# Will this change to a Trainium2 kernel pass its check?

The kernel runs 3 model parts in a row (opt350, modernb, gemma1b) on the 8 cores of one Trainium2 chip. It is written with Tile and Bass and kept as a source tree under src/, which a build step joins into one file. The check builds it, runs it in the instruction-level simulator with the race detector on, and compares the outputs with a reference. The source before the change passes.

## The change

~~~diff
--- a/src/common/colnorm.py
+++ b/src/common/colnorm.py
@@ -1,4 +1,6 @@
 from concourse import mybir
+from src.common.ahead import warm
+from src.common.power import power
 ALU = mybir.AluOpType
 Square = mybir.ActivationFunctionType.Square
 def sum_tiles(cx, bank, src, ready):
@@ -8,27 +10,13 @@
     for j in range(tiles):
         last = pe.eng.matmul(bank, lhsT=cx.ones[:], rhs=src[:, j, :], start=j == 0, stop=j == tiles - 1)
     return pe.tick(last)
-def sum_down(cx, cell, src, ones, ready):
-    pe = cx.pe
-    pe.see(*ready)
-    tiles = src.shape[1]
-    for j in range(tiles):
-        last = pe.eng.matmul(cell, lhsT=src[:, j, :], rhs=ones[:, 0:1], start=j == 0, stop=j == tiles - 1)
-    return pe.tick(last)
-def spread_power(cx, t, n, cell, wide, count, eps, ready):
-    pe, dve, pool = cx.pe, cx.dve, cx.pool
-    dve.see(*ready)
-    pool.see(dve.tick(dve.eng.tensor_scalar(t.ms[0:n, :], cell, 1.0 / count, eps, op0=ALU.mult, op1=ALU.add)))
-    dve.see(pool.tick(pool.eng.tensor_tensor(t.rstd[0:n, :], t.ms[0:n, :], cx.mhalf[0:n, 0:1], ALU.pow)))
-    mark = dve.tick(dve.eng.tensor_scalar_mul(t.diag[0:n, 0:n], cx.ident32[0:n, 0:n], t.rstd[0:n, 0:1]))
-    pe.see(mark)
-    return pe.tick(pe.eng.matmul(wide, lhsT=cx.ones32[0:n, :], rhs=t.diag[0:n, 0:n], start=True, stop=True))
 def norm_tiles(cx, t, out, v, gain, eps, bank, ready):
     act, dve = cx.act, cx.dve
     tiles, n = v.shape[1], v.shape[2]
     act.see(*ready)
     rounded = act.tick(act.eng.copy(t.vb[:], v))
     mark = sum_tiles(cx, bank[:, 0:n], t.vb[:], [rounded])
+    warm(cx, 2, cx.ring.peek(cx.pe))
     dve.see(rounded)
     dve.do(dve.eng.tensor_copy(t.c[:], v))
     dve.see(mark)
@@ -38,9 +26,8 @@
     squared = act.tick(act.eng.activation(t.sqb[:], t.c[:], Square))
     dve.see(c)
     dve.tick(dve.eng.tensor_tensor(t.cg[:], t.c[:], gain.unsqueeze(2).to_broadcast([128, tiles, n]), ALU.mult))
-    mark = sum_down(cx, bank[0:n, n:n + 1], t.sqb[:], cx.ones, [squared])
-    wide = bank[:, 2 * n:3 * n]
-    mark = spread_power(cx, t, n, bank[0:n, n:n + 1], wide, 128 * tiles, eps, [mark])
-    dve.see(mark)
-    return dve.tick(dve.eng.tensor_tensor(out, t.cg[:], wide.unsqueeze(1).to_broadcast([128, tiles, n]), ALU.mult))
+    mark = sum_tiles(cx, bank[:, n:2 * n], t.sqb[:], [squared])
+    warm(cx, 2, cx.ring.peek(cx.pe))
+    dve.see(power(cx, t.wide[:], bank[:, n:2 * n], 1.0 / (128 * tiles), eps, [mark]), dve.last())
+    return dve.tick(dve.eng.tensor_tensor(out, t.cg[:], t.wide[:].unsqueeze(1).to_broadcast([128, tiles, n]), ALU.mult))
 
--- a/src/common/consts.py
+++ b/src/common/consts.py
@@ -2,6 +2,7 @@
 from src.common.arena import BF, F32
 ALU = mybir.AluOpType
 OUT = -(2.0 ** 100)
+EPSILONS = (1e-5, 1e-6, 0.0)
 def place_consts(cx):
     m = cx.mem
     cx.ident = m.place("ident", "const", 0, [128, 128])
@@ -12,8 +13,8 @@
     cx.vrows = m.place("vrows", "const", 1664, [128, 128])
     cx.vcols = m.place("vcols", "const", 1920, [128, 128], F32)
     cx.spare = m.place("spare", "const", 7424, [1, 16], F32)
-    cx.mhalf = m.place("mhalf", "const", 9760, [128, 48], F32)
-    return [cx.ident, cx.ones, cx.ident32, cx.ones32, cx.odd, cx.vrows, cx.mhalf]
+    cx.mhalf = m.place("mhalf", "const", 9760, [128, 1], F32)
+    cx.eps = {eps: m.place(f"eps{i}", "const", 9792 + 32 * i, [128, 1], F32) for i, eps in enumerate(EPSILONS)}
 def diagonal(cx, t, rows, cols, step=1, first=0):
     pool = cx.pool
     pool.do(pool.eng.memset(t[:], 0.0))
@@ -25,6 +26,8 @@
     cx.marks["ident"] = diagonal(cx, cx.ident, 128, 128)
     cx.marks["ones"] = pool.tick(pool.eng.memset(cx.ones[:], 1.0))
     pool.tick(pool.eng.memset(cx.mhalf[:], -0.5))
+    for eps in EPSILONS:
+        cx.marks["eps"] = pool.tick(pool.eng.memset(cx.eps[eps][:], eps))
     cx.marks["odd"] = diagonal(cx, cx.odd, 96, 48, step=2, first=1)
 def build_consts32(cx):
     pool = cx.pool
--- a/src/common/exchange.py
+++ b/src/common/exchange.py
@@ -67,7 +67,7 @@
         here, read = cc.sems
         for arm in cx.tc.SwitchCoreId(POOL, n=512):
             me = arm.logical % 8
-            targets = [d for d in (1, 2, -1, -2) if 0 <= me - d < 8]
+            targets = [d for d in (2, 1, -1, -2) if 0 <= me - d < 8]
             far = [d for d in targets if (me - d) // 4 != me // 4]
             near = [d for d in targets if d not in far]
             for i, d in enumerate([*near[:2], *far, *near[2:]]):
--- a/src/common/norm.py
+++ b/src/common/norm.py
@@ -1,4 +1,5 @@
 from concourse import mybir
+from src.common.power import power
 ALU = mybir.AluOpType
 Identity = mybir.ActivationFunctionType.Identity
 class Stats:
@@ -9,16 +10,18 @@
         self.rows, m = rows, 6 * chunks
         self.pair, self.mean, self.var = s[:, m:m + 2], s[:, m:m + 1], s[:, m + 1:m + 2]
         self.rstd, self.off = s[:, m + 2:m + 3], s[:, m + 3:m + 4]
-def row_stats(cx, st, parts, eps):
-    dve, pool = cx.dve, cx.pool
+def row_stats(cx, st, parts, eps, off=False):
+    dve = cx.dve
     for c, (src, mark) in enumerate(parts):
         dve.see(mark)
         dve.tick(dve.eng.bn_stats(st.word[c], src))
     dve.see(dve.last())
-    dve.do(dve.eng.bn_aggr(st.pair, st.words))
-    pool.see(dve.tick(dve.eng.tensor_scalar_add(st.var, st.var, eps)))
-    rstd = pool.do(pool.eng.tensor_tensor(st.rstd, st.var, cx.mhalf[0:st.rows, 0:1], ALU.pow))
-    return rstd, pool.tick(pool.eng.tensor_scalar(st.off, st.mean, st.rstd, -1.0, op0=ALU.mult, op1=ALU.mult))
+    mark = dve.tick(dve.eng.bn_aggr(st.pair, st.words))
+    rstd = power(cx, st.rstd, st.var, 1.0, eps, [mark])
+    if not off:
+        return rstd, None
+    dve.see(rstd)
+    return rstd, dve.tick(dve.eng.tensor_scalar(st.off, st.mean, st.rstd, -1.0, op0=ALU.mult, op1=ALU.mult))
 def scale_rows(lane, cx, out, src, st, ready):
     lane.see(*ready)
     if lane is cx.act:
--- /dev/null
+++ b/src/common/power.py
@@ -0,0 +1,9 @@
+from concourse import mybir
+Ln = mybir.ActivationFunctionType.Ln
+Exp = mybir.ActivationFunctionType.Exp
+def power(cx, out, src, scale, eps, ready):
+    act = cx.act
+    act.see(cx.marks["eps"], *ready)
+    act.do(act.eng.activation(out, src, Ln, bias=cx.eps[eps][0:out.shape[0], :], scale=scale))
+    return act.tick(act.eng.activation(out, out, Exp, scale=-0.5))
+
--- a/src/common/rings.py
+++ b/src/common/rings.py
@@ -9,10 +9,12 @@
         self.turn = i + 1
         pe.see(*self.credit[i])
         return i, self.duos[i]
-    def peek(self, pe):
+    def next(self, pe):
         i = self.turn % len(self.duos)
         pe.see(*self.credit[i])
-        return self.duos[i]
+        return i, self.duos[i]
+    def peek(self, pe):
+        return self.next(pe)[1]
     def give(self, i, *marks):
         self.credit[i] = marks
 class Side:
--- a/src/gemma1b/cache.py
+++ b/src/gemma1b/cache.py
@@ -5,10 +5,10 @@
 ALU = mybir.AluOpType
 X = mybir.AxisListType.X
 TURNS = [(s, f, b) for s in range(OWN) for f in (0, 1) for b in range(BLK)]
-def turn_keys(cx, t, *lanes):
+def turn_keys(cx, t, *lanes, stay=False):
     pe, ring = cx.pe, cx.ring
     out = t.kT[:].rearrange("p s f b c -> p (s f b c)")
-    r, duo = ring.take(pe)
+    r, duo = ring.next(pe) if stay else ring.take(pe)
     ends = []
     for half, lane in enumerate(lanes):
         lo = t.turned_keys
--- a/src/gemma1b/heads.py
+++ b/src/gemma1b/heads.py
@@ -1,20 +1,15 @@
 from concourse import mybir
 from src.common.consts import column
 from src.common.matmul import standing
+from src.common.power import power
 from src.gemma1b.config import BLK, D, E, EPS, OWN, TOK
 ALU = mybir.AluOpType
 X = mybir.AxisListType.X
 Square = mybir.ActivationFunctionType.Square
 N = 6 * TOK
-def weights(cx, t):
-    pool = cx.pool
-    for i, (v, qk) in enumerate(((0.0, 1.0 / E), (1.0 / D, EPS / D), (EPS, EPS * EPS))):
-        pool.do(pool.eng.memset(t.parts6[0:N, i:i + 1], qk))
-        pool.do(pool.eng.memset(t.parts6[0:TOK, i:i + 1], v))
-    return pool.last()
 def project(cx, t, w, y1T, ready):
     pe, dve, ring = cx.pe, cx.dve, cx.ring
-    dve.see(t.weighted, *ready)
+    dve.see(*ready)
     gain = lambda lo, hi: t.gain[:, 0, lo:hi].unsqueeze(2).to_broadcast([128, hi - lo, TOK])
     dve.tick(dve.eng.tensor_tensor(t.xq[:, 0:6, :], y1T[:], gain(0, 6), ALU.mult))
     pe.see(dve.tick(dve.eng.tensor_tensor(t.xq[:, 6:9, :], y1T[:, 0:3, :], gain(6, 9), ALU.mult)))
@@ -27,56 +22,50 @@
     dve.tick(dve.eng.tensor_tensor(t.xsq[:, 0:6, :], y1T[:], y1T[:], ALU.mult))
     dve.do(dve.eng.tensor_tensor(t.xsq[:, 6:9, :], y1T[:, 0:3, :], y1T[:, 0:3, :], ALU.mult))
     dve.do(dve.eng.tensor_reduce(t.xsum[:], t.xsq[:].rearrange("p j c -> p c j"), X, ALU.add))
-    summed = dve.tick(dve.eng.tensor_copy(t.xsum6[:], t.xsum[:].unsqueeze(1).to_broadcast([128, 6, TOK])))
+    for heads, scale in ((slice(0, 1), 1.0), (slice(1, 6), EPS)):
+        n = heads.stop - heads.start
+        summed = dve.tick(dve.eng.tensor_scalar(t.xsum6[:, heads], t.xsum[:].unsqueeze(1).to_broadcast([128, n, TOK]), scale / D,
+                                                scale * EPS / 128, op0=ALU.mult, op1=ALU.add))
     return r, duo, full, summed
 def heads(cx, t, y1T, projected):
-    pe, act, dve, pool, ring = cx.pe, cx.act, cx.dve, cx.pool, cx.ring
+    pe, act, dve, ring = cx.pe, cx.act, cx.dve, cx.ring
     r, duo, full, summed = projected
     raw = duo[:, 0:2 * N].rearrange("p (h f c) -> p h f c", h=6, f=2)
+    s, cells = ring.take(pe)
+    pe.see(summed)
+    pe.eng.matmul(cells[:, 0:N], lhsT=cx.ones32[:], rhs=t.xsum6[:].rearrange("p h c -> p (h c)"), start=True, stop=False)
     act.see(full)
-    squared = act.tick(act.eng.activation(t.sq6[:], raw, Square))
+    squared = act.tick(act.eng.activation(t.sq6[:], raw[:, 1:6], Square, scale=E ** -0.5))
     by_core = lambda x: x.rearrange("p a (r c) -> p a r c", r=8)
     x = t.pack[:, :, 24:36].rearrange("p r (j c) -> p j r c", j=6)
-    read = act.tick(act.eng.copy(t.vraw[:], raw[:, 0]))
+    dve.see(squared)
+    with cx.nc.allow_low_precision(reason="only the result of the sum is bf16"):
+        part = dve.tick(dve.eng.tensor_reduce(t.part6[:], t.sq6[:].rearrange("p h f c -> p h c f"), X, ALU.add))
+    pe.see(part)
+    sums = pe.tick(pe.eng.matmul(cells[:, TOK:N], lhsT=cx.ones[:], rhs=t.part6[:].rearrange("p h c -> p (h c)"), start=False,
+                                 stop=True))
+    factor = power(cx, t.wide6[:].rearrange("p h c -> p (h c)"), cells[:, 0:N], 1.0, 0.0, [sums])
     copied = act.tick(act.eng.copy(x, by_core(y1T[:])))
-    s, cells = ring.take(pe)
-    pe.see(summed)
-    dve.see(pe.tick(pe.eng.matmul(cells[0:N, 0:1], lhsT=t.xsum6[:].rearrange("p h c -> p (h c)"), rhs=cx.ones32[:, 0:1],
-                                  start=True, stop=True)))
-    dve.tick(dve.eng.tensor_scalar(t.ms6[:], cells[0:N, 0:1], t.parts6[0:N, 1:2], t.parts6[0:N, 2:3], op0=ALU.mult, op1=ALU.add))
-    dve.see(squared)
-    part = dve.tick(dve.eng.tensor_reduce(t.part6[:], t.sq6[:].rearrange("p h f c -> p h c f"), X, ALU.add))
-    dve.see(read)
-    qk = raw[:, 1:6]
     gain = t.gqk[:].unsqueeze(3).to_broadcast([128, 5, 2, TOK])
-    dve.do(dve.eng.tensor_tensor(t.qk[:], qk, gain, ALU.mult))
-    pe.see(part)
-    sums = pe.tick(pe.eng.matmul(cells[0:N, 512:513], lhsT=t.part6[:].rearrange("p h c -> p (h c)"), rhs=cx.ones32[:, 0:1],
-                                 start=True, stop=True))
-    dve.see(sums)
-    pool.see(dve.tick(dve.eng.tensor_scalar(t.ms6[:], cells[0:N, 512:513], t.parts6[0:N, 0:1], t.ms6[:], op0=ALU.mult, op1=ALU.add)))
-    factor = pool.tick(pool.eng.tensor_tensor(t.rstd6[:], t.ms6[:], cx.mhalf[0:N, 0:1], ALU.pow))
+    dve.do(dve.eng.tensor_tensor(t.qk[:], raw[:, 1:6], gain, ALU.mult))
     dve.do(dve.eng.tensor_scalar_mul(t.turn[:], t.qk[:], column(cx, "gemma1b_sin")))
     cos = column(cx, "gemma1b_cos")
     dve.tick(dve.eng.scalar_tensor_tensor(t.turned[:, :, 0, :], t.qk[:, :, 0, :], cos, t.turn[:, :, 1, :],
                                           op0=ALU.mult, op1=ALU.subtract))
     dve.tick(dve.eng.scalar_tensor_tensor(t.turned[:, :, 1, :], t.qk[:, :, 1, :], cos, t.turn[:, :, 0, :],
                                           op0=ALU.mult, op1=ALU.add))
-    dve.see(factor)
-    pe.see(dve.tick(dve.eng.tensor_scalar_mul(t.diag6[:], cx.ident32[0:N, 0:N], t.rstd6[:, 0:1])))
-    dve.see(pe.tick(pe.eng.matmul(cells[:, 0:N], lhsT=cx.ones32[0:N, :], rhs=t.diag6[:], start=True, stop=True)))
-    wide = by_core(cells[:, 0:N].rearrange("p (h c) -> p h c", h=6))
+    dve.see(factor, dve.last())
+    wide = by_core(t.wide6[:])
     for f in (0, 1):
         out = t.pack[:, :, 8 * f:8 * f + 8].rearrange("p r (h c) -> p h r c", h=4)
         dve.tick(dve.eng.tensor_tensor(out, by_core(t.turned[:, 0:4, f, :]), wide[:, 1:5], ALU.mult))
     last = []
-    dve.see(copied)
-    for at, src, h in ((16, t.turned[:, 4, :, :], 5), (20, t.vraw, 0)):
+    for at, src, h in ((16, t.turned[:, 4, :, :], 5), (20, raw[:, 0], 0)):
         out = t.pack[:, :, at:at + 4].rearrange("p r (f c) -> p f r c", f=2)
-        factor = wide[:, h].unsqueeze(1).to_broadcast([128, 2, 8, OWN])
-        last.append(dve.tick(dve.eng.tensor_tensor(out, by_core(src[:]), factor, ALU.mult)))
-    ring.give(r, last[1], copied)
-    ring.give(s, last[1])
+        scale = wide[:, h].unsqueeze(1).to_broadcast([128, 2, 8, OWN])
+        last.append(dve.tick(dve.eng.tensor_tensor(out, by_core(src), scale, ALU.mult)))
+    ring.give(r, last[1], squared)
+    ring.give(s, factor)
     return last[1], copied
 def new_value(cx, t, v, ready):
     pe, act, ring = cx.pe, cx.act, cx.ring
--- a/src/gemma1b/layer.py
+++ b/src/gemma1b/layer.py
@@ -7,11 +7,9 @@
 from src.gemma1b.finish import finish, residual
 from src.gemma1b.heads import heads, new_value
 from src.gemma1b.heads import project as project_tokens
-from src.gemma1b.heads import weights as factor_weights
 from src.gemma1b.mlp import choose, down, hidden, shares
 from src.gemma1b.project import project
 from src.modernb import plan as modernb_plan
-Exp = mybir.ActivationFunctionType.Exp
 Gelu = mybir.ActivationFunctionType.Gelu_apprx_tanh
 def begin(cx, g):
     plan.load_gain(cx, g)
@@ -23,7 +21,7 @@
 def turn_waiting(cx, g):
     cache.turn_keys(cx, g, cx.dve)
 def turn_norming(cx, g):
-    for _ in range(4):
+    for _ in range(2):
         cache.turn_keys(cx, g, cx.act, cx.act)
 def key_weights(cx, g, m, t, sent):
     modernb_plan.load(cx, m, 3, [sent])
@@ -36,28 +34,28 @@
     modernb_plan.load(cx, m, 4, [sent])
     plan.mlp_load(cx, g, "wgate", [], OTHERS, WITH_MODERNB)
     g.w.update(cx.stream.run(plan.projections(cx, g, ("wk", "wq")), after=[t.down_free], who=ZERO))
+def turn_rest(cx, g, m):
+    for _ in range(2):
+        cache.turn_keys(cx, g, cx.dve, cx.act, stay=True)
     values(cx, g, 0, g.keys_turned)
     g.w["wo"] = cx.stream.load(*plan.rows(cx, "w_o", g.wo[:]), after=[m.kv_used])
 WITH_MODERNB = 2
 AHEAD = 5
 def mlp_weights(cx, g, m):
-    for who in (ZERO, OTHERS):
-        plan.mlp_load(cx, g, "wup", [m.up_free], who)
+    plan.mlp_load(cx, g, "wup", [m.up_free], OTHERS)
     plan.mlp_load(cx, g, "wdown", [m.picked], OTHERS, 0, AHEAD)
 def small(cx, g):
     cache.clear_new(cx, g)
-    g.weighted = factor_weights(cx, g)
     cache.gains(cx, g)
 def tokens(cx, g, m):
     with section(cx, "gemma1b_tokens"):
         cx.pe.see(*g.w["wgate"])
         projected = project_tokens(cx, g, g.w, m.y1T, [m.picked])
         marks = heads(cx, g, m.y1T, projected)
-        for name in ("wgate", "wdown"):
+        for name in ("wgate", "wup", "wdown"):
             plan.mlp_load(cx, g, name, [marks[0]], ZERO)
 def attention(cx, g):
     with section(cx, "gemma1b_attention"):
-        load_table(cx, Exp)
         q = g.got[:, 0:16].rearrange("p (f h c) -> p f h c", f=2, h=4)
         k, v = (g.got[:, at:at + 4].rearrange("p (f c) -> p f c", f=2) for at in (16, 20))
         x = g.got[:, 24:36].rearrange("p (j c) -> p j c", j=6)
@@ -67,8 +65,8 @@
         value = new_value(cx, g, v, [])
         shifted = att.peak(cx, g, duo, full)
         mix = att.weigh(cx, g, r, duo, shifted, [value, *g.values])
+        plan.mlp_load(cx, g, "wdown", [project(cx, g, g.w, [mix])], OTHERS, AHEAD, 8)
         load_table(cx, Gelu)
-        plan.mlp_load(cx, g, "wdown", [project(cx, g, g.w, [mix])], OTHERS, AHEAD, 8)
         choose(cx, g)
         warm(cx, 12, cx.ring.peek(cx.pe))
 def feed(cx, g):
--- a/src/gemma1b/plan.py
+++ b/src/gemma1b/plan.py
@@ -36,12 +36,9 @@
     t.xsq = small("xsq", [128, KT, TOK])
     t.xsum = small("xsum", [128, TOK])
     t.xsum6 = small("xsum6", [128, 6, TOK])
-    t.part6 = small("part6", [128, 6, TOK])
-    t.parts6 = small("parts6", [96, 3])
-    t.ms6 = small("ms6", [96, 1])
-    t.rstd6 = small("rstd6", [96, 1])
-    t.diag6 = small("diag6", [96, 96])
-    t.sq6 = small("sq6", [128, 6, 2, TOK])
+    t.part6 = small("part6", [128, 5, TOK], bf)
+    t.wide6 = small("wide6", [128, 6, TOK])
+    t.sq6 = small("sq6", [128, 5, 2, TOK])
     t.gain = small("gain", [128, 4, KT])
     t.gqk = small("gqk", [128, 5, 2])
     t.tail = small("tail", [1, 128], bf)
@@ -49,9 +46,7 @@
     t.xg1 = small("xg1", [128, KT, OWN])
     t.sq = small("sq", [128, KT, OWN])
     t.part2 = small("part2", [128, OWN], bf)
-    t.ms2 = small("ms2", [128, OWN])
     t.rstd2 = small("rstd2", [128, OWN])
-    t.vraw = small("vraw", [128, 2, TOK])
     t.qk = small("qk", [128, 5, 2, TOK])
     t.turn = small("turn", [128, 5, 2, TOK])
     t.turned = small("turned", [128, 5, 2, TOK])
--- a/src/gemma1b/project.py
+++ b/src/gemma1b/project.py
@@ -15,9 +15,9 @@
     dve.see(squared)
     with cx.nc.allow_low_precision(reason="only the result of the sum is bf16"):
         mark = dve.tick(dve.eng.tensor_reduce(t.part2[:], t.sq[:].rearrange("p j c -> p c j"), X, ALU.add))
-    by_gain(cx, t.xg1[:], y, t.gain[:, 1, :])
+    scaled = by_gain(cx, t.xg1[:], y, t.gain[:, 1, :])
     rstd, mark = inverse_rms(cx, t, t.part2[:], OWN, D, duo[:, 512:1024], mark)
-    dve.see(mark)
+    dve.see(mark, scaled)
     wide = rstd.unsqueeze(1).to_broadcast([128, KT, OWN])
     dve.do(dve.eng.tensor_tensor(t.y[:], t.xg1[:], wide, ALU.mult))
     mark = dve.tick(dve.eng.tensor_tensor(t.x2[:], t.y[:], t.x[:], ALU.add))
--- a/src/gemma1b/rms.py
+++ b/src/gemma1b/rms.py
@@ -1,5 +1,5 @@
 from concourse import mybir
-from src.common.colnorm import spread_power
+from src.common.power import power
 from src.gemma1b.config import EPS
 ALU = mybir.AluOpType
 X = mybir.AxisListType.X
@@ -10,15 +10,10 @@
     with cx.nc.allow_low_precision(reason="only the result of the sum may be bf16"):
         return dve.tick(dve.eng.tensor_reduce(part, folded, X, ALU.add))
 def inverse_rms(cx, t, part, n, count, bank, mark):
-    pe, dve, pool = cx.pe, cx.dve, cx.pool
+    pe = cx.pe
     pe.see(mark)
-    if n > 2:
-        full = pe.tick(pe.eng.matmul(bank[0:n, 0:1], lhsT=part, rhs=cx.ones32[:, 0:1], start=True, stop=True))
-        return bank[:, 32:32 + n], spread_power(cx, t, n, bank[0:n, 0:1], bank[:, 32:32 + n], count, EPS, [full])
     full = pe.tick(pe.eng.matmul(bank[:, 0:n], lhsT=cx.ones[:], rhs=part, start=True, stop=True))
-    dve.see(full)
-    pool.see(dve.tick(dve.eng.tensor_scalar(t.ms2[:, 0:n], bank[:, 0:n], 1.0 / count, EPS, op0=ALU.mult, op1=ALU.add)))
-    return t.rstd2[:, 0:n], pool.tick(pool.eng.tensor_tensor(t.rstd2[:, 0:n], t.ms2[:, 0:n], cx.mhalf[:, 0:n], ALU.pow))
+    return t.rstd2[:, 0:n], power(cx, t.rstd2[:, 0:n], bank[:, 0:n], 1.0 / count, EPS, [full])
 def by_gain(cx, out, src, gain, ready=()):
     dve = cx.dve
     dve.see(*ready)
--- a/src/modernb/layer.py
+++ b/src/modernb/layer.py
@@ -1,13 +1,14 @@
 from concourse import mybir
 from src.common.consts import N_FIRST, N_ROWS, turn_vectors
 from src.common.section import section
-from src.common.ahead import load_table, shift_chunks
+from src.common.ahead import load_table
 from src.modernb import bands, mlp, plan, qkv, scores, window
 from src.modernb.enter import enter
 from src.modernb.mix import mix
 from src.modernb.probs import close_probs, open_probs
 from src.modernb.project import add_heads, open_sum, second_norm
 Gelu = mybir.ActivationFunctionType.Gelu_apprx_tanh
+Ln = mybir.ActivationFunctionType.Ln
 def tables(cx, m):
     m.tables = bands.load_turns(cx, m)
 def begin(cx, m):
@@ -41,12 +42,12 @@
     with section(cx, "modernb_queries", by_lanes=[m.qT]):
         m.q_mark = qkv.queries(cx, m, m.w)
         loads(m.q_used)
-def windows(cx, m, acc):
+def windows(cx, m, acc, meanwhile):
     with section(cx, "modernb_windows", by_lanes=[m.win, m.pT]):
         m.pad = cx.pool.tick(cx.pool.eng.memset(m.pT[:, 1152:1216], 0.0))
         m.opened = scores.open_scores(cx, m, [])
         open_sum(cx, m, acc, [])
-        shift_chunks(cx, 72)
+        meanwhile()
         window.cut(cx, cx.act, m, 6, 6, [0])
         keys = [window.cut(cx, cx.dve, m, 0, 6, [0, 2, 3]), window.cut(cx, cx.act, m, 0, 6, [1, 4])]
         m.kv_free = [keys, window.cut(cx, cx.act, m, 6, 6, [1, 2, 3, 4])]
@@ -61,13 +62,14 @@
         v.append(window.values(cx, m, 1, duo, []))
         cx.ring.give(r, v[1])
         p = close_probs(cx, m, probs, aug)
-        load_table(cx, Gelu)
         m.heads_free = add_heads(cx, m, m.w, acc, mix(cx, m, [*p, *v, m.pad]))
         m.h2_mark = second_norm(cx, m, acc, m.heads_free)
+        load_table(cx, Gelu)
 def feed(cx, m, acc, first, loads):
     with section(cx, "modernb_mlp"):
         first()
         hid = mlp.gate_up(cx, m, m.w, [m.h2_mark])
+        load_table(cx, Ln)
         m.up_free = cx.pe.last()
         m.picked = mlp.down(cx, m, m.w, acc, hid)
         loads()
--- a/src/modernb/plan.py
+++ b/src/modernb/plan.py
@@ -48,9 +48,7 @@
     t.cg = m.place("m_cg", "act", 3840, [128, KT, OWN], F32)
     t.vb = m.place("m_vb", "act", 2112, [128, KT, OWN])
     t.sqb = m.place("m_sqb", "act", 2688, [128, KT, OWN])
-    t.ms = m.place("m_ms", "act", 27328, [OWN, 1], F32)
-    t.rstd = m.place("m_rstd", "act", 27360, [OWN, 1], F32)
-    t.diag = m.place("m_diag", "act", 27392, [OWN, OWN], F32)
+    t.wide = m.place("m_wide", "act", 27392, [128, OWN], F32)
     t.h2T = m.place("m_h2T", "act", 28576, [128, KT, OWN])
     t.gelu = m.place("m_gelu", "act", 27712, [128, HT, OWN])
     t.hidT = m.place("m_hidT", "act", 0, [128, HT, OWN])
--- a/src/opt350/layer.py
+++ b/src/opt350/layer.py
@@ -69,9 +69,9 @@
         loads(early)
         waiting()
         marks = add_peers(cx, t, acc)
+        second_norm(cx, t, acc, marks)
         norming()
         warm(cx, 8)
-        second_norm(cx, t, acc, marks)
 def rest(cx, t):
     norm_rest(cx, t)
 
--- a/src/opt350/project.py
+++ b/src/opt350/project.py
@@ -32,7 +32,7 @@
 def first_norm(cx, t, acc, marks, duo):
     st = Stats(cx.stat, OWN, 2)
     halves = [acc[0:OWN, 0:512], acc[0:OWN, 512:1024]]
-    rstd, off = row_stats(cx, st, list(zip(halves, marks)), EPS)
+    rstd, off = row_stats(cx, st, list(zip(halves, marks)), EPS, off=True)
     a = scale_rows(cx.act, cx, t.xn[:, 0:512], halves[0], st, [off])
     b = scale_rows(cx.dve, cx, t.xn[:, 512:1024], halves[1], st, [rstd])
     t.scaled = (a, b)
--- a/src/schedule.py
+++ b/src/schedule.py
@@ -60,7 +60,7 @@
         modernb.keys(cx, m, t.y0, t.y0_marks, lambda: opt.rest(cx, t))
     modernb.queries(cx, m, lambda sent: gemma.attention_weights(cx, g, m, t, sent))
     with exchange.long(cx, [y0_slots, y1_slots]) as rows:
-        modernb.windows(cx, m, acc)
+        modernb.windows(cx, m, acc, lambda: gemma.turn_rest(cx, g, m))
         rows.send(0, t.y0[:])
     modernb.attention(cx, m, acc)
     with exchange.gather(cx, g.x2all[:].rearrange("p r j c -> p r (j c)"), g.x2[:].rearrange("p j c -> p (j c)"),
~~~

## Review

The diff alters turn_keys with a stay option and splits the key turning in src/gemma1b/layer.py. This look is to find out what order the loads and turns have there around key_weights and attention_weights, and what the function that gets values and w_o waits for.

~~~text
$ cat -n src/gemma1b/layer.py | sed -n '1,80p'
1	from concourse import mybir
2	from src.common.section import section
3	from src.common.ahead import load_table, warm
4	from src.common.stream import OTHERS, ZERO
5	from src.gemma1b import attention as att
6	from src.gemma1b import cache, plan
7	from src.gemma1b.finish import finish, residual
8	from src.gemma1b.heads import heads, new_value
9	from src.gemma1b.heads import project as project_tokens
10	from src.gemma1b.heads import weights as factor_weights
11	from src.gemma1b.mlp import choose, down, hidden, shares
12	from src.gemma1b.project import project
13	from src.modernb import plan as modernb_plan
14	Exp = mybir.ActivationFunctionType.Exp
15	Gelu = mybir.ActivationFunctionType.Gelu_apprx_tanh
16	def begin(cx, g):
17	    plan.load_gain(cx, g)
18	    g.shared = shares(cx, g)
19	def keys(cx, g, s, after):
20	    g.staged[s] = cx.stream.load(*plan.cache(cx, "k", s, g.kst[s][:]), after=after)
21	def values(cx, g, s, after=()):
22	    g.values += cx.stream.load(*plan.cache(cx, "v", s, g.v[:, s, 0:17, :]), after=after)
23	def turn_waiting(cx, g):
24	    cache.turn_keys(cx, g, cx.dve)
25	def turn_norming(cx, g):
26	    for _ in range(4):
27	        cache.turn_keys(cx, g, cx.act, cx.act)
28	def key_weights(cx, g, m, t, sent):
29	    modernb_plan.load(cx, m, 3, [sent])
30	    values(cx, g, 1, [t.wo_free])
31	    g.w.update(cx.stream.run(plan.projections(cx, g, ("wv",)), after=[t.up_free], who=ZERO))
32	    plan.mlp_load(cx, g, "wgate", [t.down_free], OTHERS, 0, WITH_MODERNB)
33	def clear(cx, g, t):
34	    cache.clear_values(cx, g, [t.wo_free])
35	def attention_weights(cx, g, m, t, sent):
36	    modernb_plan.load(cx, m, 4, [sent])
37	    plan.mlp_load(cx, g, "wgate", [], OTHERS, WITH_MODERNB)
38	    g.w.update(cx.stream.run(plan.projections(cx, g, ("wk", "wq")), after=[t.down_free], who=ZERO))
39	    values(cx, g, 0, g.keys_turned)
40	    g.w["wo"] = cx.stream.load(*plan.rows(cx, "w_o", g.wo[:]), after=[m.kv_used])
41	WITH_MODERNB = 2
42	AHEAD = 5
43	def mlp_weights(cx, g, m):
44	    for who in (ZERO, OTHERS):
45	        plan.mlp_load(cx, g, "wup", [m.up_free], who)
46	    plan.mlp_load(cx, g, "wdown", [m.picked], OTHERS, 0, AHEAD)
47	def small(cx, g):
48	    cache.clear_new(cx, g)
49	    g.weighted = factor_weights(cx, g)
50	    cache.gains(cx, g)
51	def tokens(cx, g, m):
52	    with section(cx, "gemma1b_tokens"):
53	        cx.pe.see(*g.w["wgate"])
54	        projected = project_tokens(cx, g, g.w, m.y1T, [m.picked])
55	        marks = heads(cx, g, m.y1T, projected)
56	        for name in ("wgate", "wdown"):
57	            plan.mlp_load(cx, g, name, [marks[0]], ZERO)
58	def attention(cx, g):
59	    with section(cx, "gemma1b_attention"):
60	        load_table(cx, Exp)
61	        q = g.got[:, 0:16].rearrange("p (f h c) -> p f h c", f=2, h=4)
62	        k, v = (g.got[:, at:at + 4].rearrange("p (f c) -> p f c", f=2) for at in (16, 20))
63	        x = g.got[:, 24:36].rearrange("p (j c) -> p j c", j=6)
64	        cx.dve.tick(cx.dve.eng.tensor_copy(g.x[:, 0:6, :], x))
65	        cx.dve.tick(cx.dve.eng.tensor_copy(g.x[:, 6:9, :], x[:, 0:3, :]))
66	        r, duo, full = att.scores(cx, g, q, k, g.keys_turned)
67	        value = new_value(cx, g, v, [])
68	        shifted = att.peak(cx, g, duo, full)
69	        mix = att.weigh(cx, g, r, duo, shifted, [value, *g.values])
70	        load_table(cx, Gelu)
71	        plan.mlp_load(cx, g, "wdown", [project(cx, g, g.w, [mix])], OTHERS, AHEAD, 8)
72	        choose(cx, g)
73	        warm(cx, 12, cx.ring.peek(cx.pe))
74	def feed(cx, g):
75	    with section(cx, "gemma1b_mlp"):
76	        down(cx, g, g.w, [hidden(cx, g, g.w)])
77	        cx.sp.see(g.w["wdown"])
78	def last(cx, g):
79	    with section(cx, "gemma1b_residual"):
80	        rest = residual(cx, g)
~~~

The diff gives turn_keys in src/gemma1b/cache.py a keyword stay. This look is to find out which banks, progress counters and marks each turn uses, and when keys_turned is set, so that two turns fewer before and two later can be followed.

~~~text
$ cat -n src/gemma1b/cache.py | sed -n '1,70p'
1	from concourse import mybir
2	from src.common.consts import OUT, ROW, columns
3	from src.common.rings import as_bf16
4	from src.gemma1b.config import BLK, OWN
5	ALU = mybir.AluOpType
6	X = mybir.AxisListType.X
7	TURNS = [(s, f, b) for s in range(OWN) for f in (0, 1) for b in range(BLK)]
8	def turn_keys(cx, t, *lanes):
9	    pe, ring = cx.pe, cx.ring
10	    out = t.kT[:].rearrange("p s f b c -> p (s f b c)")
11	    r, duo = ring.take(pe)
12	    ends = []
13	    for half, lane in enumerate(lanes):
14	        lo = t.turned_keys
15	        blocks = TURNS[lo:lo + 8]
16	        t.turned_keys += len(blocks)
17	        bank = as_bf16(duo)[:, half * 1024:half * 1024 + 128 * len(blocks)]
18	        for i, (s, f, b) in enumerate(blocks):
19	            pe.see(t.staged[s])
20	            last = pe.eng.transpose(bank[:, i * 128:(i + 1) * 128], t.kst[s][:, b, f * 128:(f + 1) * 128], cx.ident[:])
21	        lane.see(pe.tick(last))
22	        cut = out[:, lo * 128:(lo + len(blocks)) * 128]
23	        ends.append(lane.tick(lane.eng.copy(cut, bank) if lane is cx.act else lane.eng.tensor_copy(cut, bank)))
24	    ring.give(r, *ends)
25	    t.keys_turned += ends
26	def clear_new(cx, t):
27	    pool = cx.pool
28	    t.cleared = pool.do(pool.eng.memset(t.sum8[:], 0.0))
29	    for tile in (t.xg, t.part4, t.high, t.low, t.parts):
30	        pool.do(pool.eng.memset(tile[:], 0.0))
31	    pool.do(pool.eng.memset(t.tail[:, 1:128], OUT))
32	    pool.do(pool.eng.memset(t.tail[:, 0:1], 0.0))
33	def clear_values(cx, t, ready):
34	    pool = cx.pool
35	    pool.see(*ready)
36	    for s in range(OWN):
37	        pool.do(pool.eng.memset(t.v[:, s, BLK, :], 0.0))
38	def gains(cx, t):
39	    dve = cx.dve
40	    dve.see(t.gain_in)
41	    dve.tick(dve.eng.tensor_scalar_add(t.gain4[:], t.gain4[:], 1.0))
42	    dve.see(t.cleared)
43	    with cx.nc.allow_low_precision(reason="a single one and zeros"):
44	        dve.tick(dve.eng.tensor_reduce(t.sum8[:, 0:16], cx.ident[:].rearrange("p (r c) -> p c r", c=16), X, ALU.add))
45	    dve.tick(dve.eng.tensor_reduce(t.sum4[:], cx.ident32[:].rearrange("p (b q) -> p q b", q=32), X, ALU.add))
46	    at = ROW["gemma1b_g_a"][0]
47	    dve.tick(dve.eng.tensor_scalar_add(t.gain[:].rearrange("p n j -> p (n j)"), cx.vcols[:, at:at + 36], 1.0))
48	    for h in range(5):
49	        dve.tick(dve.eng.tensor_copy(t.gqk[:, h, :], columns(cx, "gemma1b_g_qn" if h < 4 else "gemma1b_g_kn")))
~~~

The diff drops small tiles in src/gemma1b/plan.py and adds wide6. This look is to find out where the small tiles and the key, value and weight tiles of gemma lie, and whose bytes they take over.

~~~text
$ cat -n src/gemma1b/plan.py | sed -n '1,80p'
1	from types import SimpleNamespace
2	from concourse import bass
3	from src.common.arena import F32
4	from src.common.stream import ZERO
5	from src.gemma1b.config import BLK, D, E, FF, HALF, HID, HID4, KT, OUT4, OWN, TOK, ZERO_HID
6	SMALL = 4608
7	def place(cx):
8	    m = cx.mem
9	    t = SimpleNamespace(w={}, turned_keys=0, keys_turned=[], staged={}, values=[])
10	    t.kT = m.place("g_kT", "east", 0, [128, OWN, 2, BLK, 128])
11	    t.kst = [m.place(f"g_kst{s}", "eastmid", 17408 + 8704 * s, [128, BLK, E]) for s in range(OWN)]
12	    t.v = m.place("g_v", "eastmid", 26112, [128, OWN, BLK + 1, E])
13	    mlp = lambda tile: tile[:, 0:KT * HID].rearrange("p (j c) -> p j c", j=KT)
14	    t.wgate, t.wup = mlp(cx.up), mlp(cx.down)
15	    t.wdown = cx.low[0:HALF, 0:8 * D].rearrange("p (a n) -> p a n", a=8)
16	    view = lambda lo, n: cx.up[:, lo:lo + KT * n].rearrange("p (j c) -> p j c", j=KT)
17	    t.wk, t.wv, t.wq = view(0, E), view(KT * E, E), view(2 * KT * E, 1024)
18	    t.wo = m.place("g_wo", "west", 0, [128, 8, D])
19	    t.mine = m.place("g_mine", "west", 50688, [HALF, 2, 4, 32])
20	    t.some = m.place("g_some", "west", 51200, [128, 8], F32)
21	    t.other = m.place("g_other", "west", 51232, [128, 1], F32)
22	    t.gain4 = m.place("g_gain4", "const", 2432, [128, OUT4])
23	    at = SMALL
24	    def small(name, shape, dtype=F32):
25	        nonlocal at
26	        size = (4 if dtype is F32 else 2)
27	        for n in shape[1:]:
28	            size *= n
29	        out = m.place(f"g_{name}", "act", at, shape, dtype)
30	        at += -(-size // 32) * 32
31	        return out
32	    bf = cx.ones.dtype
33	    t.pack = small("pack", [128, 8, 36], bf)
34	    t.got = small("got", [128, 36], bf)
35	    t.xq = small("xq", [128, KT, TOK], bf)
36	    t.xsq = small("xsq", [128, KT, TOK])
37	    t.xsum = small("xsum", [128, TOK])
38	    t.xsum6 = small("xsum6", [128, 6, TOK])
39	    t.part6 = small("part6", [128, 6, TOK])
40	    t.parts6 = small("parts6", [96, 3])
41	    t.ms6 = small("ms6", [96, 1])
42	    t.rstd6 = small("rstd6", [96, 1])
43	    t.diag6 = small("diag6", [96, 96])
44	    t.sq6 = small("sq6", [128, 6, 2, TOK])
45	    t.gain = small("gain", [128, 4, KT])
46	    t.gqk = small("gqk", [128, 5, 2])
47	    t.tail = small("tail", [1, 128], bf)
48	    t.x = small("x", [128, KT, OWN])
49	    t.xg1 = small("xg1", [128, KT, OWN])
50	    t.sq = small("sq", [128, KT, OWN])
51	    t.part2 = small("part2", [128, OWN], bf)
52	    t.ms2 = small("ms2", [128, OWN])
53	    t.rstd2 = small("rstd2", [128, OWN])
54	    t.vraw = small("vraw", [128, 2, TOK])
55	    t.qk = small("qk", [128, 5, 2, TOK])
56	    t.turn = small("turn", [128, 5, 2, TOK])
57	    t.turned = small("turned", [128, 5, 2, TOK])
58	    t.peak = small("peak", [128, 8])
59	    t.top = small("top", [8, 1])
60	    t.tops = small("tops", [8, OWN, BLK + 1, 4])
61	    t.pT = small("pT", [128, OWN, BLK + 1, 4], bf)
62	    t.sums = small("sums", [128, 8])
63	    t.rsum = small("rsum", [128, 8])
64	    t.mixT = small("mixT", [128, 8, OWN], bf)
65	    t.y = small("y", [128, KT, OWN])
66	    t.x2 = small("x2", [128, KT, OWN])
67	    t.x2all = small("x2all", [128, 8, KT, OWN])
68	    t.sq2 = small("sq2", [128, 8, KT, OWN])
69	    t.xg = small("xg", [128, KT, 32], bf)
70	    t.part4 = small("part4", [128, 32])
71	    t.high = small("high", [128, KT, 32], bf)
72	    t.low = small("low", [128, KT, 32], bf)
73	    t.ms4 = small("ms4", [128, 1])
74	    t.rstd4 = small("rstd4", [128, 1])
75	    t.sumsq = small("sumsq", [128, 1])
76	    t.gelu = small("gelu", [128, HID4], bf)
77	    t.hid = small("hid", [128, HID4], bf)
78	    t.hidT = small("hidT", [HALF, 2, 128], bf)
79	    t.part_out = small("part_out", [128, OUT4], bf)
80	    t.parts = small("parts", [128, D], bf)
~~~

The gemma files showed that v begins at 26112 of eastmid, where kst1 lies, and that TURNS is consumed in blocks of eight per lane. This look is to find out who takes, peeks at or gives ring banks, since the diff keeps turns on the next bank and warms it.

~~~text
$ grep -rnE 'ring\.|Ring\(|norm_tiles\(|warm\(|shift_chunks|place_consts|load_table|second_norm\(|turn_norming|turn_waiting' src
src/opt350/layer.py:30:    t.open = cx.ring.take(cx.pe)
src/opt350/layer.py:32:    warm(cx, 5, cx.ring.peek(cx.pe))
src/opt350/layer.py:35:    warm(cx, 2, cx.ring.take(cx.pe, spare)[1])
src/opt350/layer.py:37:    warm(cx, 4, cx.duos[spare])
src/opt350/layer.py:43:        warm(cx, 9, cx.side.take(cx.pe))
src/opt350/layer.py:45:        s, duo = cx.ring.take(cx.pe)
src/opt350/layer.py:47:        warm(cx, 5, cx.ring.peek(cx.pe))
src/opt350/layer.py:48:        cx.ring.give(r, t.scaled[0], t.scaled[1])
src/opt350/layer.py:49:        cx.ring.give(s, *t.x1)
src/opt350/layer.py:73:        warm(cx, 8)
src/opt350/layer.py:74:        second_norm(cx, t, acc, marks)
src/opt350/probs.py:13:        _, duo = ring.take(pe, r)
src/opt350/probs.py:30:        ring.give(r, t.weights[i])
src/opt350/attention.py:11:    warm(cx, 3, cx.duos[1])
src/opt350/attention.py:13:    warm(cx, 4, cx.duos[1])
src/opt350/attention.py:54:    _, duo = cx.ring.take(cx.pe, 0)
src/opt350/attention.py:60:    warm(cx, 3, cx.ring.take(cx.pe, 1)[1])
src/opt350/attention.py:62:    cx.ring.give(0, turn_mix(cx, t, 1, duo, [second]))
src/opt350/ffn.py:14:    r, duo = ring.take(pe)
src/opt350/ffn.py:25:    ring.give(r, marks[3], marks[7])
src/opt350/ffn.py:33:            r, duo = ring.take(pe)
src/opt350/ffn.py:45:                        ring.give(r, *marks[-2:])
src/opt350/ffn.py:61:        r, duo = ring.take(pe)
src/opt350/ffn.py:75:        ring.give(r, *ends)
src/opt350/scores.py:14:    _, duo = ring.take(pe, r)
src/opt350/scores.py:32:    ring.give(r, mark)
src/opt350/second_norm.py:5:    r, spare = cx.ring.take(pe)
src/opt350/second_norm.py:16:            cx.ring.give(r, mark)
src/opt350/second_norm.py:19:def second_norm(cx, t, acc, marks):
src/opt350/qkv.py:8:    _, duo = ring.take(pe, i)
src/opt350/qkv.py:20:    ring.give(i, *marks)
src/opt350/qkv.py:26:    _, duo = ring.take(pe, i)
src/opt350/qkv.py:36:    ring.give(i, q, k)
src/opt350/qkv.py:41:    _, duo = ring.take(pe, i)
src/opt350/qkv.py:50:    ring.give(i, v)
src/gemma1b/layer.py:3:from src.common.ahead import load_table, warm
src/gemma1b/layer.py:23:def turn_waiting(cx, g):
src/gemma1b/layer.py:25:def turn_norming(cx, g):
src/gemma1b/layer.py:60:        load_table(cx, Exp)
src/gemma1b/layer.py:70:        load_table(cx, Gelu)
(108 lines in all)
~~~

The diff changes the order in src/schedule.py, where turn_rest now runs inside the windows stage. This look is to find out which loads, exchanges and turns come before and after that stage.

~~~text
$ cat -n src/schedule.py | sed -n '1,80p'
1	from src.common import exchange
2	from src.common.arena import BF, F32
3	from src.common.consts import build_consts32, place_consts
4	from src.common.core import Core
5	from src.common.rings import Side
6	from src.common.section import section
7	from src.gemma1b import layer as gemma
8	from src.gemma1b import plan as gemma_plan
9	from src.modernb import layer as modernb
10	from src.modernb import plan as modernb_plan
11	from src.opt350 import layer as opt
12	from src.opt350 import plan as opt_plan
13	def gathered(cx, name, rows, width):
14	    tile = cx.nc.dram_tensor(name, [8 * rows, width], BF)
15	    return tile, [tile[r * rows:(r + 1) * rows, :] for r in range(1, 8)]
16	def store(cx, out, own, tile, rows):
17	    cx.nc.sync.dma_start(out=out[0:rows, :], in_=own[:])
18	    cx.nc.sync.dma_start(out=out[rows:8 * rows, :], in_=tile[rows:8 * rows, :], cond=cx.sp.pid == 0, max_dma_last_dim=4096)
19	def run(tc, ins, outs):
20	    nc = tc.nc
21	    cx = Core(tc, ins, outs)
22	    cx.side = Side(cx.duos[3])
23	    cx.stat = cx.mem.place("stat", "const", 7168, [128, 64], F32)
24	    place_consts(cx)
25	    t, m, g = opt_plan.place(cx), modernb_plan.place(cx), gemma_plan.place(cx)
26	    y0_in, y0_slots = gathered(cx, "y0_in", 96, 1024)
27	    y1_in, y1_slots = gathered(cx, "y1_in", 48, 768)
28	    acc = cx.duos[3]
29	    flat = lambda x: x[:, :, :].rearrange("p a c -> p (a c)")
30	    with exchange.alltoall(cx, t.heads[:], t.mixT[:], "R p (S c) -> S p R c") as heads:
31	        with section(cx, "opt350_heads"):
32	            opt.begin(cx, t, lambda: modernb.tables(cx, m))
33	            modernb.begin(cx, m)
34	            build_consts32(cx)
35	            gemma.begin(cx, g)
36	            opt.heads(cx, t)
37	        heads.send()
38	        heads.finish()
39	    tokens = [[flat(t.x1P[:, d, 4 * h:4 * h + 4, :]) for d in range(3)] for h in (0, 1)]
40	    sums = [[flat(x) for x in half] for half in t.part_in]
41	    with exchange.four(cx, tokens[0] + tokens[1] + sums[0] + sums[1], 2) as peers:
42	        modernb.constants(cx, m, lambda: opt.open_project(cx, t), lambda spare: opt.spread_gains(cx, t, spare), lambda sent: (
43	            t.w.update(cx.stream.run(opt_plan.down_loads(cx, t, 1), [sent])), modernb.weights(cx, m, 1, [])))
44	        opt.project(cx, t)
45	        for h in (0, 1):
46	            peers.send(tokens[h], [flat(t.x1T[:, 4 * h:4 * h + 4, :])] * 3)
47	        opt.up_own(cx, t, lambda sent: (gemma.keys(cx, g, 0, [sent, t.east_free]), gemma.keys(cx, g, 1, [t.wo_free]),
48	                                        modernb.weights(cx, m, 2, [])))
49	        opt.peers(cx, t, lambda: gemma.clear(cx, g, t))
50	        peers.send(sums[0], [flat(x) for x in t.part_out[0]])
51	        opt.peers_rest(cx, t)
52	        peers.send(sums[1], [flat(x) for x in t.part_out[1]])
53	        modernb.slots(cx, m)
54	    pieces = lambda x: [flat(x[:, 6 * h:6 * h + 6, :]) for h in (0, 1)]
55	    links = {-2: ([flat(m.kv[0])], [flat(m.last)]), -1: (pieces(m.kv[1]), pieces(m.mine)),
56	             1: (pieces(m.kv[2]), pieces(m.mine)), 2: ([flat(m.kv[3])], [flat(m.first)])}
57	    with exchange.neighbours(cx, links):
58	        opt.down_own(cx, t, lambda sent: gemma.key_weights(cx, g, m, t, sent), lambda: gemma.turn_waiting(cx, g),
59	                     lambda: gemma.turn_norming(cx, g))
60	        modernb.keys(cx, m, t.y0, t.y0_marks, lambda: opt.rest(cx, t))
61	    modernb.queries(cx, m, lambda sent: gemma.attention_weights(cx, g, m, t, sent))
62	    with exchange.long(cx, [y0_slots, y1_slots]) as rows:
63	        modernb.windows(cx, m, acc)
64	        rows.send(0, t.y0[:])
65	    modernb.attention(cx, m, acc)
66	    with exchange.gather(cx, g.x2all[:].rearrange("p r j c -> p r (j c)"), g.x2[:].rearrange("p j c -> p (j c)"),
67	                         "R p c -> S p R c") as x2:
68	        modernb.feed(cx, m, acc, lambda: gemma.small(cx, g), lambda: gemma.mlp_weights(cx, g, m))
69	    with exchange.from_zero(cx, g.got[:], [g.pack[:, r, :] for r in range(8)]):
70	        gemma.tokens(cx, g, m)
71	    modernb.out(cx, m, acc)
72	    gemma.attention(cx, g)
73	    x2.send()
74	    rows.send(1, m.y1[:])
75	    x2.finish()
76	    quarter = [slice(288 * q, 288 * q + 288) for q in range(4)]
77	    with exchange.to_zero(cx, [[g.parts[16 * r:16 * r + 16, cut] for cut in quarter] for r in range(1, 8)],
78	                          [g.part_out[32 * q:32 * q + 16, :] for q in range(4)], rows):
79	        gemma.feed(cx, g)
80	    store(cx, outs[0], t.y0, y0_in, 96)
~~~

The plan placed gemma tiles in east, eastmid, west and act by offset. This look is to find out which other tiles are placed in east and eastmid, so that bytes which the later turns read and write can be compared.

~~~text
$ grep -rnE '"(east|eastmid|east[a-z]+)"|"const", [0-9]|def place|section\(cx, "' src
src/opt350/layer.py:39:    with section(cx, "opt350_project"):
src/opt350/layer.py:51:    with section(cx, "opt350_up_own", cx.sp, by_lanes=[t.hidT]):
src/opt350/layer.py:56:    with section(cx, "opt350_peers", by_lanes=[t.hidT]):
src/opt350/layer.py:63:    with section(cx, "opt350_peers_rest", by_lanes=[t.hidT]):
src/opt350/layer.py:67:    with section(cx, "opt350_down_own", by_lanes=[t.hidT, t.y0], apart=[cx.act]):
src/opt350/plan.py:5:def place(cx):
src/opt350/plan.py:8:    t.x = m.place("o_x", "east", 0, [128, BLK, D])
src/opt350/plan.py:9:    t.xT = m.place("o_xT", "east", 12 * K, [128, KT, TOK])
src/opt350/plan.py:10:    t.wq = m.place("o_wq", "east", 24 * K, [128, KT, 128])
src/opt350/plan.py:11:    t.wk = m.place("o_wk", "east", 26 * K, [128, KT, 128])
src/opt350/plan.py:12:    t.wv = m.place("o_wv", "east", 28 * K, [128, KT, 128])
src/opt350/plan.py:30:    t.gm = m.place("o_gm", "const", 3072, [OWN + 1, 2, D])
src/opt350/plan.py:39:    t.y0 = m.place("o_y0", "eastmid", 44544, [OWN, D])
src/gemma1b/layer.py:52:    with section(cx, "gemma1b_tokens"):
src/gemma1b/layer.py:59:    with section(cx, "gemma1b_attention"):
src/gemma1b/layer.py:75:    with section(cx, "gemma1b_mlp"):
src/gemma1b/layer.py:79:    with section(cx, "gemma1b_residual"):
src/gemma1b/layer.py:81:    with section(cx, "gemma1b_finish"):
src/gemma1b/plan.py:7:def place(cx):
src/gemma1b/plan.py:10:    t.kT = m.place("g_kT", "east", 0, [128, OWN, 2, BLK, 128])
src/gemma1b/plan.py:11:    t.kst = [m.place(f"g_kst{s}", "eastmid", 17408 + 8704 * s, [128, BLK, E]) for s in range(OWN)]
src/gemma1b/plan.py:12:    t.v = m.place("g_v", "eastmid", 26112, [128, OWN, BLK + 1, E])
src/gemma1b/plan.py:22:    t.gain4 = m.place("g_gain4", "const", 2432, [128, OUT4])
src/modernb/layer.py:20:    with section(cx, "modernb_constants", cx.sp):
src/modernb/layer.py:29:    with section(cx, "modernb_slots"):
src/modernb/layer.py:34:    with section(cx, "modernb_keys"):
src/modernb/layer.py:41:    with section(cx, "modernb_queries", by_lanes=[m.qT]):
src/modernb/layer.py:45:    with section(cx, "modernb_windows", by_lanes=[m.win, m.pT]):
src/modernb/layer.py:54:    with section(cx, "modernb_attention"):
src/modernb/layer.py:68:    with section(cx, "modernb_mlp"):
src/modernb/layer.py:75:    with section(cx, "modernb_out"):
src/modernb/plan.py:4:def place(cx):
src/modernb/plan.py:15:    t.mask = m.place("m_mask", "const", 7488, [128, WIN])
src/modernb/plan.py:16:    t.maskT = m.place("m_maskT", "const", 7840, [HALF, 2, OWN])
src/modernb/plan.py:17:    t.sel = m.place("m_sel", "const", 8032, [12, KT, HALF])
src/modernb/plan.py:18:    t.cosT = m.place("m_cosT", "const", 9088, [128, OWN], F32)
src/modernb/plan.py:19:    t.sinT = m.place("m_sinT", "const", 9280, [128, OWN], F32)
src/modernb/plan.py:20:    t.rot = m.place("m_rot", "const", 9472, [128, 128])
src/modernb/plan.py:21:    t.sign = m.place("m_sign", "const", 9728, [128, 1], F32)
src/schedule.py:23:    cx.stat = cx.mem.place("stat", "const", 7168, [128, 64], F32)
(55 lines in all)
~~~

The schedule has the windows stage inside exchange.long, and the diff puts the loads of turn_rest there; the bank list was cut short, so the users of the ring in modernb stay open. This look is to find out what the windows stage does around meanwhile and what kv_used is.

~~~text
$ cat -n src/modernb/layer.py | sed -n '28,88p'
28	def slots(cx, m):
29	    with section(cx, "modernb_slots"):
30	        bands.clear_slots(cx, m)
31	def weights(cx, m, batch, after):
32	    plan.load(cx, m, batch, after)
33	def keys(cx, m, y0, ready, meanwhile):
34	    with section(cx, "modernb_keys"):
35	        r, duo = cx.ring.take(cx.pe)
36	        mark = enter(cx, m, y0, ready, duo)
37	        cx.ring.give(r, mark, m.xT_mark)
38	        meanwhile()
39	        m.kv_used = qkv.keys_values(cx, m, m.w, [mark], [])
40	def queries(cx, m, loads):
41	    with section(cx, "modernb_queries", by_lanes=[m.qT]):
42	        m.q_mark = qkv.queries(cx, m, m.w)
43	        loads(m.q_used)
44	def windows(cx, m, acc):
45	    with section(cx, "modernb_windows", by_lanes=[m.win, m.pT]):
46	        m.pad = cx.pool.tick(cx.pool.eng.memset(m.pT[:, 1152:1216], 0.0))
47	        m.opened = scores.open_scores(cx, m, [])
48	        open_sum(cx, m, acc, [])
49	        shift_chunks(cx, 72)
50	        window.cut(cx, cx.act, m, 6, 6, [0])
51	        keys = [window.cut(cx, cx.dve, m, 0, 6, [0, 2, 3]), window.cut(cx, cx.act, m, 0, 6, [1, 4])]
52	        m.kv_free = [keys, window.cut(cx, cx.act, m, 6, 6, [1, 2, 3, 4])]
53	def attention(cx, m, acc):
54	    with section(cx, "modernb_attention"):
55	        scores.close_scores(cx, m, m.opened, [m.kv_free[0], m.q_mark])
56	        scores.lower(cx, m)
57	        v = []
58	        probs = open_probs(cx, m, lambda: v.append(window.values(cx, m, 0, acc, [m.kv_free[1]])))
59	        aug = scores.shift(cx, m, acc, v)
60	        r, duo = cx.ring.take(cx.pe)
61	        v.append(window.values(cx, m, 1, duo, []))
62	        cx.ring.give(r, v[1])
63	        p = close_probs(cx, m, probs, aug)
64	        load_table(cx, Gelu)
65	        m.heads_free = add_heads(cx, m, m.w, acc, mix(cx, m, [*p, *v, m.pad]))
66	        m.h2_mark = second_norm(cx, m, acc, m.heads_free)
67	def feed(cx, m, acc, first, loads):
68	    with section(cx, "modernb_mlp"):
69	        first()
70	        hid = mlp.gate_up(cx, m, m.w, [m.h2_mark])
71	        m.up_free = cx.pe.last()
72	        m.picked = mlp.down(cx, m, m.w, acc, hid)
73	        loads()
74	def out(cx, m, acc):
75	    with section(cx, "modernb_out"):
76	        mlp.turn_out(cx, m, [mlp.keep(cx, m, acc)])
~~~

The earlier list was cut before modernb and common. This look is to find out where ring banks are taken, peeked at and given in modernb, as turn_keys with stay=True and warm depend on them.

~~~text
$ grep -rnE 'ring\.(take|give|peek)|Ring\(|norm_tiles\(|def |by_lanes|apart|ring =|turn =|cx\.duos\[' src/modernb
src/modernb/mix.py:5:def mix(cx, t, ready):
src/modernb/mix.py:6:    pe, dve, act, ring = cx.pe, cx.dve, cx.act, cx.ring
src/modernb/mix.py:8:    r, duo = ring.take(pe)
src/modernb/mix.py:19:    s, other = ring.take(pe)
src/modernb/mix.py:32:    ring.give(r, dve.last())
src/modernb/mix.py:33:    ring.give(s, *marks)
src/modernb/layer.py:11:def tables(cx, m):
src/modernb/layer.py:13:def begin(cx, m):
src/modernb/layer.py:19:def constants(cx, m, first, then, loads):
src/modernb/layer.py:22:        r, duo = cx.ring.take(cx.pe)
src/modernb/layer.py:23:        cx.ring.give(r, bands.finish(cx, m, m.edge, m.built, m.tables, duo))
src/modernb/layer.py:28:def slots(cx, m):
src/modernb/layer.py:31:def weights(cx, m, batch, after):
src/modernb/layer.py:33:def keys(cx, m, y0, ready, meanwhile):
src/modernb/layer.py:35:        r, duo = cx.ring.take(cx.pe)
src/modernb/layer.py:37:        cx.ring.give(r, mark, m.xT_mark)
src/modernb/layer.py:40:def queries(cx, m, loads):
src/modernb/layer.py:41:    with section(cx, "modernb_queries", by_lanes=[m.qT]):
src/modernb/layer.py:44:def windows(cx, m, acc):
src/modernb/layer.py:45:    with section(cx, "modernb_windows", by_lanes=[m.win, m.pT]):
src/modernb/layer.py:53:def attention(cx, m, acc):
src/modernb/layer.py:60:        r, duo = cx.ring.take(cx.pe)
src/modernb/layer.py:62:        cx.ring.give(r, v[1])
src/modernb/layer.py:67:def feed(cx, m, acc, first, loads):
src/modernb/layer.py:74:def out(cx, m, acc):
src/modernb/probs.py:5:def column(a, k, j):
src/modernb/probs.py:7:def open_probs(cx, t, between):
src/modernb/probs.py:8:    pe, ring = cx.pe, cx.ring
src/modernb/probs.py:13:        r, duo = ring.take(pe)
src/modernb/probs.py:26:def close_probs(cx, t, taken, augmented):
src/modernb/probs.py:27:    pe, act, ring = cx.pe, cx.act, cx.ring
src/modernb/probs.py:38:        ring.give(r, mark)
src/modernb/window.py:4:def cut(cx, lane, t, first, tiles, pieces=range(5)):
src/modernb/window.py:11:def values(cx, t, k, duo, ready):
src/modernb/mlp.py:8:def gate_up(cx, t, w, ready):
src/modernb/mlp.py:9:    pe, act, dve, ring = cx.pe, cx.act, cx.dve, cx.ring
src/modernb/mlp.py:13:        r, duo = ring.take(pe)
src/modernb/mlp.py:25:        ring.give(r, g, mark)
src/modernb/mlp.py:28:def down(cx, t, w, acc, ready):
src/modernb/mlp.py:40:def keep(cx, t, acc):
(75 lines in all)
~~~

The diff makes stay use next of src/common/rings.py. This look is to find out how turn and credit are set and whether a bank that was taken and not given can be handed out again.

~~~text
$ cat -n src/common/rings.py | sed -n '1,40p'
1	from src.common.arena import BF
2	class DuoRing:
3	    def __init__(self, duos):
4	        self.duos = duos
5	        self.credit = [()] * len(duos)
6	        self.turn = 0
7	    def take(self, pe, i=None):
8	        i = self.turn % len(self.duos) if i is None else i
9	        self.turn = i + 1
10	        pe.see(*self.credit[i])
11	        return i, self.duos[i]
12	    def peek(self, pe):
13	        i = self.turn % len(self.duos)
14	        pe.see(*self.credit[i])
15	        return self.duos[i]
16	    def give(self, i, *marks):
17	        self.credit[i] = marks
18	class Side:
19	    def __init__(self, duo):
20	        self.duo, self.credit = duo, []
21	    def take(self, pe):
22	        pe.see(*self.credit)
23	        return self.duo
24	def as_bf16(duo):
25	    return duo.bitcast(BF)
~~~

The ring code showed that credit stays the old marks until give, so a bank taken and still in use is not protected. This look is to find out which banks open_scores in src/modernb/scores.py holds when turn_rest asks for the next one.

~~~text
$ cat -n src/modernb/scores.py | sed -n '1,75p'
1	from concourse import mybir
2	from src.common.rings import as_bf16
3	from src.modernb.config import KT, OWN, WIN
4	ALU = mybir.AluOpType
5	X = mybir.AxisListType.X
6	def open_scores(cx, t, ready):
7	    pe, ring = cx.pe, cx.ring
8	    pe.see(*ready)
9	    taken = [ring.take(pe), ring.take(pe)]
10	    banks = [taken[0][1][:, 0:512], taken[0][1][:, 512:1024], taken[1][1][:, 0:512]]
11	    for bank in banks:
12	        for p in (0, 64):
13	            s = slice(p, p + 64)
14	            rhs = t.mask[s, :].unsqueeze(1).to_broadcast([64, 2, WIN])
15	            pe.eng.matmul(bank[s, 0:2 * WIN], lhsT=cx.ident[s, s], rhs=rhs, start=True, stop=False)
16	    return taken, banks
17	def close_scores(cx, t, opened, ready):
18	    pe, dve, ring = cx.pe, cx.dve, cx.ring
19	    taken, banks = opened
20	    pe.see(*ready)
21	    marks = []
22	    for b, bank in enumerate(banks):
23	        for i in (0, 1):
24	            j = 2 * b + i
25	            for p in (0, 64):
26	                last = pe.eng.matmul(bank[p:p + OWN, i * WIN:(i + 1) * WIN], lhsT=t.qT[p:p + 64, j, :],
27	                                     rhs=t.win[p:p + 64, j, :], start=False, stop=i == 1)
28	        marks.append(pe.tick(last))
29	    tops = []
30	    for b, bank in enumerate(banks):
31	        dve.see(marks[b])
32	        view = bank[:, 0:2 * WIN].rearrange("p (i c) -> p i c", i=2)
33	        tops.append(dve.tick(dve.eng.tensor_reduce(t.neg[:, 2 * b:2 * b + 2], view, X, ALU.max, negate=True)))
34	    ring.give(taken[0][0], tops[1])
35	    ring.give(taken[1][0], tops[2])
36	def lower(cx, t):
37	    dve = cx.dve
38	    dve.see(dve.last())
39	    dve.do(dve.eng.tensor_copy(t.shift[:, :, 0], t.neg[:]))
40	    t.low = dve.tick(dve.eng.tensor_tensor(t.shift[:, :, 1], t.neg[:], t.shift[:, :, 0], ALU.subtract))
41	def shift(cx, t, duo, ready):
42	    pe, dve = cx.pe, cx.dve
43	    pe.see(t.low, *ready)
44	    bank = as_bf16(duo)[0:12, 1024:1152]
45	    dve.see(pe.tick(pe.eng.transpose(bank, t.shift[:].rearrange("p j two -> p (j two)"), cx.ident[:])))
46	    marks = []
47	    for a in (0, 1):
48	        row = bank[:, 64 * a:64 * a + OWN].unsqueeze(1).to_broadcast([12, KT, OWN])
49	        marks.append(dve.tick(dve.eng.tensor_tensor(t.aug[:, a], row, t.sel[:, :, 0:OWN], ALU.mult)))
50	    return marks
~~~

The windows stage is a section with lanes for win and pT, and values and w_o are now loaded inside it. This look is to find out what the section in src/common does with waits.

~~~text
$ grep -rnE . src/common/section.py
1:from contextlib import contextmanager
2:def names_in(instructions):
3:    aps = [getattr(a, "bass_ap", None) for i in instructions for a in (*i.ins, *i.outs)]
4:    return {ap.tensor.name for ap in aps if ap is not None}
5:class Open:
6:    def __init__(self, cx, closer):
7:        self.cx, self.closer, self.done, self.count = cx, closer, {}, 0
8:    def close(self, tensors):
9:        self.closer.eng.wait_ge(*self.closer.last()).then_inc(self.cx.fin, 1)
10:        self.count += 1
11:        return self.set(self.count, tensors)
12:    def set(self, count, tensors):
13:        self.done[(self.cx.fin, count)] = [t[:] for t in tensors]
14:        return count
15:    def free(self, marks, *tensors):
16:        self.closer.see(*marks)
17:        self.close(tensors)
18:@contextmanager
19:def section(cx, name, closer=None, by_lanes=(), apart=()):
20:    nc, closer = cx.nc, closer or cx.pool
21:    cx.in_order()
22:    before = {i.name for i in nc.all_instructions()}
23:    state = Open(cx, closer)
24:    with cx.tc.tile_critical(name=name, done=state.done):
25:        entered = state.close([])
26:        yield state
27:        for lane in cx.lanes:
28:            if lane is not closer and lane.n and lane not in apart:
29:                closer.see(lane.last())
30:        seen = names_in(i for i in nc.all_instructions() if i.name not in before)
31:        early = {ap.tensor.name for aps in state.done.values() for ap in aps}
32:        late = [t for t in cx.mem.tensors() if t.name in seen - early]
33:        private = {t.name for t in late if cx.mem.private(t)} | {t.name for t in by_lanes}
34:        state.set(entered, [t for t in late if t.name in private])
35:        state.close([t for t in late if t.name not in private])
36:    cx.in_order()
~~~

The values and w_o loads of src/gemma1b/layer.py go through cx.stream.load. This look is to find out which queue they use and what a waiting load holds up behind it, now that they wait for later turns.

~~~text
$ cat -n src/common/stream.py | sed -n '1,75p'
1	RING = 16
2	FULL = (7 << 18, 1 << 18)
3	START = (6 << 18, 1 << 19)
4	RUN = 8192
5	ZERO, OTHERS = ("zero",), ("others",)
6	ALL = ZERO + OTHERS
7	def cuts(n, parts):
8	    at = [n * i // parts for i in range(parts + 1)]
9	    return list(zip(at, at[1:]))
10	class Stream:
11	    def __init__(self, tc, lane):
12	        self.lane = lane
13	        self.ring = [tc.alloc_semaphore(f"stream{i}") for i in range(RING)]
14	        self.used = [()] * RING
15	        self.count = 0
16	        self.flying = []
17	        self.limit, self.size = START
18	    def load(self, dst, src, after=(), who=ALL):
19	        self.lane.see(*after)
20	        if dst.shape[0] > 16 and dst.shape[0] % 16:
21	            even = dst.shape[0] - dst.shape[0] % 16
22	            return [mark for cut in (slice(0, even), slice(even, dst.shape[0])) for mark in self.load(dst[cut], src[cut], (), who)]
23	        if len(dst.shape) == 2:
24	            return [self.piece(dst, src, 2 * dst.shape[0] * dst.shape[1], who)]
25	        rows, tiles, width = dst.shape
26	        marks = []
27	        for left, right in cuts(width, -(-2 * width // RUN)):
28	            size = 2 * rows * tiles * (right - left)
29	            for lo, hi in cuts(tiles, min(-(-size // self.size), tiles)):
30	                piece = (dst[:, lo:hi, left:right], src[:, lo:hi, left:right])
31	                marks.append(self.piece(*piece, size * (hi - lo) // tiles, who))
32	        return marks
33	    def piece(self, dst, src, size, who=ALL):
34	        turn, slot = divmod(self.count, RING)
35	        sem = self.ring[slot]
36	        self.lane.see(*self.used[slot])
37	        self.flying = [x for x in self.flying if x[0] not in self.used[slot]]
38	        while any(sum(n for _, n, cores in self.flying if core in cores) + size > self.limit for core in who):
39	            mark = next(mark for mark, _, cores in self.flying if set(cores) & set(who))
40	            self.lane.see(mark)
41	            self.flying = [x for x in self.flying if x[0] != mark]
42	        cond = None if who == ALL else self.lane.pid == 0 if who == ZERO else self.lane.pid != 0
43	        self.lane.eng.dma_start(out=dst, in_=src, cond=cond, max_dma_last_dim=RUN).then_inc(sem, 16)
44	        self.count += 1
45	        mark = (sem, 16 * (turn + 1))
46	        self.used[slot] = (mark,)
47	        self.flying.append((mark, size, who))
48	        return mark
49	    def run(self, loads, after=(), who=ALL):
50	        return {name: self.load(dst, src, after, who) for name, (dst, src) in loads.items()}
~~~

The last lines showed that open_scores takes two ring banks and gives them only in close_scores, and that every stream load waits on its after marks in program order. The question left is whether the later turns, the moved loads and the activation-based power run without a race and match the reference. The bank passed by the modernb second norm and the act neighbours of the gemma tiles were not read and stay open.

## Verdict

1. The change moves half the norming turns into the windows stage, loads v slot 0 and w_o after them, replaces pow by Ln and Exp, and packs gemma's small tiles tighter.
2. kst1 and v slot 0 both begin at eastmid 26112 (src/gemma1b/plan.py:11-12). Before, the load waited for keys_turned after the turns. turn_rest still issues it after both turns, and cache.py:25 appends their marks to that same list, so kst1 is read first. Slot 1 begins 18 x 512 bytes later, at 35328, past the end of kst1 at 26112 + 8704 = 34816.
3. TURNS has 2 x 2 x 17 = 68 blocks. The turns now cover 8 + 32 + 28 = 68, the last lane taking four, so kT is complete.
4. open_scores holds two banks until close_scores. stay=True uses the next bank without moving turn, and the second turn waits for the credit of the first. This is safe if the ring has three banks, which is likely; its size was not read.
5. In windows the turns precede the cuts. For the two moved loads sp waits for the turns and for kv_used, set in modernb keys, and where needed for earlier loads (src/common/stream.py:36-40). No cycle appears.
6. In heads, wide6 is waited for through factor, and raw is released after last[1] and squared. The eps terms sum to the old ones.
7. Open: whether warm in norm_tiles can hit the bank of the modernb second norm, which act tiles border the shifted ones, and the new target order in exchange. The heaviest risk, step 2, comes out closed, so a pass is most likely.

Forecast: passes.

## The check

~~~text
tile_stack_opt350_modernb_gemma1b.py: 50 modules, 2341 lines
Relative error of output 0 in the simulator: 3.932e-03
Relative error of output 1 in the simulator: 6.183e-03
Relative error of output 2 in the simulator: 8.894e-03
1 passed
~~~

## What the pass rests on

The check passed, which does not show why; the bank of the modernb second norm, the act neighbours, the ring size and the target order stay unread. The shared bytes of kst1 and v slot 0 are guarded by keys_turned. This look asks how turn_rest now orders turns, values and w_o.

~~~text
$ cat -n src/gemma1b/layer.py | sed -n '18,46p'
18	    g.staged[s] = cx.stream.load(*plan.cache(cx, "k", s, g.kst[s][:]), after=after)
19	def values(cx, g, s, after=()):
20	    g.values += cx.stream.load(*plan.cache(cx, "v", s, g.v[:, s, 0:17, :]), after=after)
21	def turn_waiting(cx, g):
22	    cache.turn_keys(cx, g, cx.dve)
23	def turn_norming(cx, g):
24	    for _ in range(2):
25	        cache.turn_keys(cx, g, cx.act, cx.act)
26	def key_weights(cx, g, m, t, sent):
27	    modernb_plan.load(cx, m, 3, [sent])
28	    values(cx, g, 1, [t.wo_free])
29	    g.w.update(cx.stream.run(plan.projections(cx, g, ("wv",)), after=[t.up_free], who=ZERO))
30	    plan.mlp_load(cx, g, "wgate", [t.down_free], OTHERS, 0, WITH_MODERNB)
31	def clear(cx, g, t):
32	    cache.clear_values(cx, g, [t.wo_free])
33	def attention_weights(cx, g, m, t, sent):
34	    modernb_plan.load(cx, m, 4, [sent])
35	    plan.mlp_load(cx, g, "wgate", [], OTHERS, WITH_MODERNB)
36	    g.w.update(cx.stream.run(plan.projections(cx, g, ("wk", "wq")), after=[t.down_free], who=ZERO))
37	def turn_rest(cx, g, m):
38	    for _ in range(2):
39	        cache.turn_keys(cx, g, cx.dve, cx.act, stay=True)
40	    values(cx, g, 0, g.keys_turned)
41	    g.w["wo"] = cx.stream.load(*plan.rows(cx, "w_o", g.wo[:]), after=[m.kv_used])
42	WITH_MODERNB = 2
43	AHEAD = 5
44	def mlp_weights(cx, g, m):
45	    plan.mlp_load(cx, g, "wup", [m.up_free], OTHERS)
46	    plan.mlp_load(cx, g, "wdown", [m.picked], OTHERS, 0, AHEAD)
~~~

The staged tiles are read in cache.py and the list keys_turned guards the overwrite of kst1. This look is to find out every place in src that uses keys_turned, so that the list of guards for the load of v slot 0 is complete.

~~~text
$ grep -rnE 'keys_turned|turn_rest|\.kst|def see|kv_used|q_used' src
src/gemma1b/layer.py:18:    g.staged[s] = cx.stream.load(*plan.cache(cx, "k", s, g.kst[s][:]), after=after)
src/gemma1b/layer.py:37:def turn_rest(cx, g, m):
src/gemma1b/layer.py:40:    values(cx, g, 0, g.keys_turned)
src/gemma1b/layer.py:41:    g.w["wo"] = cx.stream.load(*plan.rows(cx, "w_o", g.wo[:]), after=[m.kv_used])
src/gemma1b/layer.py:64:        r, duo, full = att.scores(cx, g, q, k, g.keys_turned)
src/gemma1b/plan.py:9:    t = SimpleNamespace(w={}, turned_keys=0, keys_turned=[], staged={}, values=[])
src/gemma1b/plan.py:11:    t.kst = [m.place(f"g_kst{s}", "eastmid", 17408 + 8704 * s, [128, BLK, E]) for s in range(OWN)]
src/gemma1b/cache.py:20:            last = pe.eng.transpose(bank[:, i * 128:(i + 1) * 128], t.kst[s][:, b, f * 128:(f + 1) * 128], cx.ident[:])
src/gemma1b/cache.py:25:    t.keys_turned += ends
src/modernb/layer.py:40:        m.kv_used = qkv.keys_values(cx, m, m.w, [mark], [])
src/modernb/layer.py:44:        loads(m.q_used)
src/modernb/qkv.py:47:    t.q_used = q
src/schedule.py:63:        modernb.windows(cx, m, acc, lambda: gemma.turn_rest(cx, g, m))
src/common/lanes.py:13:    def see(self, *marks):
~~~

The grep over src showed keys_turned passed on in two places, src/gemma1b/layer.py:40 and line 64, and the listing shows turn_rest calling both turns before values. The load of w_o at line 41 waits for kv_used, which modernb keys sets before the windows stage. The question is whether the place of line 40 behind the loop is what keeps the load of v slot 0 off kst1.

In turn_rest the load of v slot 0 stands after both stayed turns, so g.keys_turned holds the marks of all 68 blocks when the stream lane sees it. v and kst1 both begin at eastmid 26112. Moved before the loop, the same wait holds the marks of the first 8 + 32 = 40 blocks, and blocks 40 to 67, all from kst1, are still to be transposed. Nothing then orders the load after those transposes, so the DMA should write kst1 while or before the tensor engine reads it.

~~~diff
--- a/src/gemma1b/layer.py
+++ b/src/gemma1b/layer.py
@@ -35,9 +35,9 @@
     plan.mlp_load(cx, g, "wgate", [], OTHERS, WITH_MODERNB)
     g.w.update(cx.stream.run(plan.projections(cx, g, ("wk", "wq")), after=[t.down_free], who=ZERO))
 def turn_rest(cx, g, m):
+    values(cx, g, 0, g.keys_turned)
     for _ in range(2):
         cache.turn_keys(cx, g, cx.dve, cx.act, stay=True)
-    values(cx, g, 0, g.keys_turned)
     g.w["wo"] = cx.stream.load(*plan.rows(cx, "w_o", g.wo[:]), after=[m.kv_used])
 WITH_MODERNB = 2
 AHEAD = 5
~~~

This likely fails with a data race: the race detector should name g_v or g_kst1 in a conflict between the DMA write of v slot 0 and a transpose read. A conflicting-bytes message on g_kst1 is the less likely form.

~~~text
tile_stack_opt350_modernb_gemma1b.py: 50 modules, 2341 lines
E   concourse.bass_interp.WorkerRaceCondition: Worker process crashed during simulation: 2 (exit code 1), 3 (exit code 1), 5 (exit code 1)
E   Worker 2 raised bass_rust.RaceCondition: Single-core race (core 1)
E   WRITE(timed_kernel/g_v_204) without proper synchronization with prior op READ(timed_kernel/g_kst1_203) which is PE instruction #828, but this WRITE is only synchronized with PE instructions through #808. The current op is SDMA packets on HWDGE queue of SP (qSPDynamicHW) engines 0,1,2,3,4,5,6,7,8,9,10,11,12,13,14,15 (#117 on engine 0).
E   Prior Instruction I-7681 :  PE Matmult out=[dt.bfloat16@duo1_set+1408:[[2048, 128], [1, 128]]] in=[dt.bfloat16@timed_kernel/ident_95_set:[[128, 128], [1, 128]], dt.bfloat16@timed_kernel/g_kst1_203_set+128:[[4352, 128], [1, 128]]] start_tensor_calc=True stop_tensor_calc=True is_transpose=True tile_size=(128, 128) tile_position=(0, 0)  layer=timed_kernel
E   Current Instruction I-7658 :  SP DMACopy wait:S[stream13]>=112 out=[dt.bfloat16@timed_kernel/g_v_204_set:[[9216, 128], [1, 768]]] in=[dt.bfloat16@gemma1b_v_past_set:[[4352, 128], [1, 768]]] queue=qSPDynamicHW mode=Copy oob_is_err=True cce_op=AluOpType.bypass single_packet=False ant_dge_precooked=True  update:S[stream4]+=16 layer=timed_kernel
E   Prior READ AP: PhysicalAccessPattern(ap=[[4352, 128], [1, 128]], offset=128, dtype=dt.bfloat16, dynamic_ap_info=None, memref='timed_kernel/g_kst1_203', memsetref='timed_kernel/g_kst1_203_set', shape_register=None, bass_ap=None)
E   Current WRITE AP: PhysicalAccessPattern(ap=[[9216, 128], [1, 768]], offset=0, dtype=dt.bfloat16, dynamic_ap_info=None, memref='timed_kernel/g_v_204', memsetref='timed_kernel/g_v_204_set', shape_register=None, bass_ap=None)
E   Shadow view of prior READ:108
E   Shadow view of current WRITE:799
E   Prior Instruction Traceback:
E     File "test_sim_stack_opt350_modernb_gemma1b.py", line 1161, in test_tile_stack_opt350_modernb_gemma1b
E       _rtest()
E     File "test_sim_stack_opt350_modernb_gemma1b.py", line 867, in test_tile_stack_opt350_modernb_gemma1b
E       _ret = tile_stack_opt350_modernb_gemma1b_kernel(tc, ins, outs)
E     File "src/main.py:8, in tile_stack_opt350_modernb_gemma1b_kernel
E       schedule__run(tc, ins, outs)
E     File "src/schedule.py:63, in schedule__run
E       modernb_layer__windows(cx, m, acc, lambda: gemma1b_layer__turn_rest(cx, g, m))
E     File "src/modernb/layer.py:50, in modernb_layer__windows
E       meanwhile()
E     File "src/schedule.py:63, in <lambda>
E       modernb_layer__windows(cx, m, acc, lambda: gemma1b_layer__turn_rest(cx, g, m))
E     File "src/gemma1b/layer.py:40, in gemma1b_layer__turn_rest
E       gemma1b_cache__turn_keys(cx, g, cx.dve, cx.act, stay=True)
E     File "src/gemma1b/cache.py:20, in gemma1b_cache__turn_keys
E       last = pe.eng.transpose(bank[:, i * 128:(i + 1) * 128], t.kst[s][:, b, f * 128:(f + 1) * 128], cx.ident[:])
E   Current Instruction Traceback:
E     File "test_sim_stack_opt350_modernb_gemma1b.py", line 1161, in test_tile_stack_opt350_modernb_gemma1b
E       _rtest()
E     File "test_sim_stack_opt350_modernb_gemma1b.py", line 867, in test_tile_stack_opt350_modernb_gemma1b
E       _ret = tile_stack_opt350_modernb_gemma1b_kernel(tc, ins, outs)
E     File "src/main.py:8, in tile_stack_opt350_modernb_gemma1b_kernel
E       schedule__run(tc, ins, outs)
E     File "src/schedule.py:63, in schedule__run
E       modernb_layer__windows(cx, m, acc, lambda: gemma1b_layer__turn_rest(cx, g, m))
E     File "src/modernb/layer.py:50, in modernb_layer__windows
E       meanwhile()
E     File "src/schedule.py:63, in <lambda>
E       modernb_layer__windows(cx, m, acc, lambda: gemma1b_layer__turn_rest(cx, g, m))
E     File "src/gemma1b/layer.py:38, in gemma1b_layer__turn_rest
...
E     File "src/common/stream.py:43, in piece
E       self.lane.eng.dma_start(out=dst, in_=src, cond=cond, max_dma_last_dim=common_stream__RUN).then_inc(sem, 16)
E   caused by RuntimeError: in instruction I-7658: OpDebugInfo(OpDebugInfoData { op_name: None, tensorizer_id: None, filename: Some("tile_stack_opt350_modernb_gemma1b.py"), lineno: Some(263), bass_funcname: Some("common_stream__Stream.piece"), kernel_name: Some("test_tile_stack_opt350_modernb_gemma1b:timed_kernel"), 
E   (The other workers' errors are in this exception's `raised`, and on stderr.)
1 failed
~~~

## Why

In src/gemma1b/plan.py, g_kst1 and g_v both begin at eastmid 26112. In turn_rest of src/gemma1b/layer.py, values(cx, g, 0, g.keys_turned) follows both stayed turns, so the list holds their end marks from src/gemma1b/cache.py when the stream load waits on it. That version passed. With only that call moved before the loop, the run failed with a RaceCondition on core 1: the DMA write of g_v on the SP queue was not synchronized with PE instruction #828, a transpose reading g_kst1. The runs isolate the place of that call, not the stay option, the Ln and Exp power or the small tiles. Loading v slot 0 with keys_turned after the last turn held before and after the change; loading it before the last two turns failed.

Read before the verdict: src/gemma1b/layer.py:1-80, src/gemma1b/cache.py:1-70, src/gemma1b/plan.py:1-80, src/schedule.py:1-80, src/modernb/layer.py:28-88, src/common/rings.py:1-40, src/modernb/scores.py:1-75, src/common/stream.py:1-75.
